# Will this change to a Trainium2 kernel pass its check?

The kernel runs 3 model parts in a row (pythia410, gru, glmedge) on the 8 cores of one Trainium2 chip. It is written with Tile and Bass and kept as a source tree under src/, which a build step joins into one file. The check builds it, runs it in the instruction-level simulator with the race detector on, and compares the outputs with a reference. The source before the change passes.

## The change

~~~diff
--- a/src/common/banks.py
+++ b/src/common/banks.py
@@ -1,5 +1,5 @@
 from src.common.types import BF16, F32, P
-BANKS = {"mm": 2, "attn": 2, "out": 1, "step": 1, "flip": 1, "warm": 1}
+BANKS = {"mm": 2, "attn": 3, "out": 1, "step": 1, "flip": 1}
 class Banks:
     def __init__(self, pool):
         self.pool = pool
--- a/src/common/warm.py
+++ b/src/common/warm.py
@@ -1,15 +1,9 @@
 from src.common.types import P
 EACH = 0.22
-LEAST = 0.6
-SHARE = 0.85
-class Warm:
-    def __init__(self, core):
-        self.core, self.bank = core, core.banks.take("warm", [P, 512])
-        self.zeros = core.tile("zeros", (512,))
-        core.dve.memset(self.zeros[:], 0.0)
-    def fill(self, gap):
-        if gap < LEAST:
-            return
-        for _ in range(int(gap * SHARE / EACH)):
-            self.core.pe.matmul(out=self.bank[:], lhsT=self.zeros[:, :P], rhs=self.zeros[:], start=True, stop=True)
+def warm_up(core, time):
+    zeros = core.tile("zeros", (512,))
+    bank = core.banks.take("attn", [P, 512], name="warm")
+    core.dve.memset(zeros[:], 0.0)
+    for _ in range(int(time / EACH)):
+        core.pe.matmul(out=bank[:], lhsT=zeros[:, :P], rhs=zeros[:], start=True, stop=True)
 
--- a/src/common/weave.py
+++ b/src/common/weave.py
@@ -19,7 +19,6 @@
         self.banks = {use: [0.0] * n for use, n in banks.items()}
         self.streams = []
         self.log = []
-        self.fill = None
     def add(self, name, stream, lead):
         self.streams.append([name, stream, lead, 0.0, next(stream, None)])
     def start(self, ready, piece):
@@ -46,7 +45,7 @@
             self.issue(best[2], best[1])
     def issue(self, s, at):
         name, stream, _, _, piece = s
-        t, pe = at, self.clock["pe"]
+        t = at
         for i, (engine, cost) in enumerate(piece.ops):
             t = max(t + HOP if i else t, self.clock[engine]) + cost
             self.clock[engine] = t
@@ -56,8 +55,6 @@
             free = self.banks[piece.bank]
             free[free.index(min(free))] = t
         self.log.append((at, t, name))
-        if self.fill and piece.ops[0][0] == "pe":
-            self.fill(at - pe)
         s[4] = next(stream, None)
         s[3] = first_end if piece.free else t
         for event in piece.gives:
--- a/src/glmedge/layer.py
+++ b/src/glmedge/layer.py
@@ -2,7 +2,7 @@
 from src.common.weave import Event, Piece
 from src.glmedge import attend, cache, config as c, norm, project, qkv, weights
 PER = 2
-GATHER = 4.5
+GATHER = 6.0
 class Layer:
     def __init__(self, core, plan):
         self.core, self.plan = core, plan
@@ -31,7 +31,7 @@
         norm.fetch(core, plan, y_mine)
         yield Piece("dve .4", needs=[there])
         y, square = norm.squares(core, plan.every)
-        yield Piece("pe .3 dve 1.3", bank="mm")
+        yield Piece("pe .3 dve 2.3", bank="mm")
         diagonal = column_scales(core, "glm", square[:], c.EPS)
         yield Piece("pe .1 dve .8", bank="mm")
         x = norm.scaled(core, plan, y, diagonal)
--- a/src/gru/layer.py
+++ b/src/gru/layer.py
@@ -2,7 +2,7 @@
 from src.common.weave import Event, Piece
 from src.gru import config as c, mlp, project, step
 BATCHES = ((0,), (1, 2), (3, 4), (5, 6), (7,))
-STATE, ROWS, FIRST = 3.6, 5.0, 5.0
+STATE, ROWS, FIRST = 6.5, 7.0, 5.0
 class Layer:
     def __init__(self, core, plan, groups):
         self.core, self.plan, self.groups = core, plan, groups
@@ -28,7 +28,7 @@
         x1, every = project.run(core, plan, b, steps, [self.half(self.groups[s // 2].odd[:], s) for s in steps])
         yield Piece("pe .45 dve 1.9", needs=[sent, *self.at_up[max(0, b - 1):b]], bank="mm")
         flat, square = mlp.center(core, every)
-        yield Piece("pe .3 dve 1.3", bank="mm")
+        yield Piece("pe .3 dve 2.3", bank="mm")
         diagonal = column_scales(core, "gru", square[:], c.EPS)
         yield Piece("pe .2 dve .25", bank="mm")
         scale = mlp.row_scales(core, diagonal)
--- a/src/pythia/streams.py
+++ b/src/pythia/streams.py
@@ -1,6 +1,6 @@
 from src.common.weave import Event, Piece
 from src.pythia import attend, combine, config as c, mlp, qkv, rope, rowmax
-FLAT, SHARES, ODD, FIRST = 6.0, 9.5, 5.5, 6.0
+FLAT, SHARES, ODD, FIRST = 7.0, 11.0, 8.0, 6.0
 def events(groups):
     for me in groups:
         for name in ("flat", "asked", "max", "hidden", "turned", "weighed", "mixed", "out", "shares", "total", "x", "sent"):
@@ -8,7 +8,7 @@
         me.at_half = [me.at_flat, me.at_flat] if me.g else [Event(), me.at_flat]
 def norms(norm, groups, at_mine, places):
     for t, loaded in enumerate([norm.at_first, norm.at_first, at_mine]):
-        yield Piece("dve 2.4", needs=[loaded])
+        yield Piece("dve 3.3", needs=[loaded])
         norm.stats(t)
         yield Piece("dve .55")
         norm.rows(t)
--- a/src/schedule.py
+++ b/src/schedule.py
@@ -1,7 +1,7 @@
 from src.common.banks import BANKS
 from src.common.core import Core
 from src.common.exchange import opened
-from src.common.warm import Warm
+from src.common.warm import warm_up
 from src.common.weave import Event, Lock, Piece, Weave
 from src.glmedge import cache, weights as glm_weights
 from src.glmedge.layer import Layer as Glm
@@ -48,7 +48,6 @@
         groups, gru, glm = self.groups, self.gru, self.glm
         last = groups[-1]
         weave, out_bank = Weave(BANKS), Lock()
-        weave.fill = self.warm.fill
         weave.clock.update(pe=BEGIN, act=ACT_BEGIN)
         self.streams = {
             "steps": gru.steps(),
@@ -74,8 +73,7 @@
         weave.run()
     def begin(self):
         core, py = self.core, self.py
-        self.warm = Warm(core)
-        self.warm.fill(BEGIN)
+        warm_up(core, BEGIN)
         self.norm.at_first = self.norm.fetch_first()
         self.rank = core.rank(core.sp)
         self.at_mine = self.norm.fetch_mine(self.rank)
~~~

## Review

The diff drops the "warm" bank of src/common/banks.py, raises "attn" from 2 to 3 and takes the warm-up tile from "attn". How does Banks turn these counts into PSUM tiles?

~~~text
$ cat -n src/common/banks.py | sed -n '1,40p'
1	from src.common.types import BF16, F32, P
2	BANKS = {"mm": 2, "attn": 2, "out": 1, "step": 1, "flip": 1, "warm": 1}
3	class Banks:
4	    def __init__(self, pool):
5	        self.pool = pool
6	    def take(self, use, shape, dtype=F32, name=None):
7	        return self.pool.tile(shape, dtype, name=name or use, tag=use, bufs=BANKS[use])
8	    def mm(self, *dims):
9	        return self.take("mm", [P, *dims])
10	    def flip(self, *dims):
11	        return self.take("flip", [P, *dims], BF16)
~~~

The diff moves the warm-up tile to the "attn" use in src/common/warm.py, and leaves open who else takes a bank. Which lines of src/ take banks, under which use and name, and which pieces of the weave name a bank?

~~~text
$ grep -rnE 'take\(|bank=|BANKS|banks\b.*=|warm' src
src/gru/step.py:6:    bank = core.banks.take("step", [P, 4, 2, c.SEQS], name="gates")
src/gru/layer.py:27:        yield Piece(f"pe {.35 * len(steps)} dve .5 pool .1", needs=needs, bank="mm", gives=[sent], lag=ROWS)
src/gru/layer.py:29:        yield Piece("pe .45 dve 1.9", needs=[sent, *self.at_up[max(0, b - 1):b]], bank="mm")
src/gru/layer.py:31:        yield Piece("pe .3 dve 1.3", bank="mm")
src/gru/layer.py:33:        yield Piece("pe .2 dve .25", bank="mm")
src/gru/layer.py:35:        yield Piece("pe 1.0 dve .8 pool .1", bank="mm", gives=[hid, self.at_up[b]], lag=ROWS)
src/gru/layer.py:37:        yield Piece("pe 1.0 dve .3", needs=[hid], bank="mm", gives=[self.at_down[b]])
src/gru/layer.py:43:        yield Piece("pe .1 act .3 pool .2", bank="flip", gives=[arrived], lag=FIRST)
src/gru/mlp.py:39:    bank = core.banks.take("flip", [n, 128], BF16, name="gru_rows_flip")
src/pythia/streams.py:16:            yield Piece("pe .7 act 1.0", bank="flip", gives=[groups[0].at_half[t]], free=True)
src/pythia/streams.py:18:    yield Piece("pe .7 act 1.1", bank="flip")
src/pythia/streams.py:30:            yield Piece("pe 1.6 dve .65", needs=[*at_qkv, me.at_half[t]], bank="mm", free=not t)
src/pythia/streams.py:34:        yield Piece("pe .45 dve .9", needs=[groups[me.g - 2].at_mixed] if me.g > 1 else (), bank="flip", gives=[me.at_asked])
src/pythia/streams.py:41:            yield me.piece("pe 2.2 act .65" if f else "pe 2.2 act 1.9", needs=needs, bank="mm", free=True, gives=[me.at_hidden] if last else ())
src/pythia/streams.py:47:            yield me.piece(f"pe {.08 + .27 * keys} dve {.12 + .5 * keys}", needs=[me.at_asked], bank="attn", free=True)
src/pythia/streams.py:49:        yield me.piece("dve .1 pe .3 dve .35", bank="flip", gives=[me.at_max])
src/pythia/streams.py:58:                yield me.piece("pe .5 act 1.9" if first else "pe .5 act .6", needs=[me.at_max, me.at_hidden], bank="attn", free=True,
src/pythia/streams.py:67:        yield me.piece("pe .15 act .4", bank="flip", gives=[me.at_mixed])
src/pythia/streams.py:73:            yield me.piece("pe 2.72 act .1 dve .7", needs=[me.at_mixed, me.at_hidden, at_down, *used], bank="mm", free=not b,
src/pythia/streams.py:89:        yield me.piece("pe .15 act .4 pool .2", needs=[me.at_total], bank="flip", gives=[arrived, me.at_sent], lag=FIRST)
src/pythia/rowmax.py:17:    bank = core.banks.take("attn", [P, PART], name="scores")
src/pythia/rowmax.py:29:    bank = core.banks.take("flip", [P, c.MY_HEADS, c.GROUP], BF16, name="neg_rows")
src/pythia/attend.py:10:    bank = core.banks.take("attn", [P, 2, c.GROUP], name="scores_t")
src/pythia/attend.py:29:        me.out = me.core.banks.take("out", [P, 2, c.MY_HEADS, c.HEAD + 1], name="py_out")
src/schedule.py:1:from src.common.banks import BANKS
src/schedule.py:4:from src.common.warm import Warm
src/schedule.py:23:    with tc.sbuf_pool(name="arena", bufs=1) as sbuf, tc.psum_pool(name="banks", bufs=1) as psum:
src/schedule.py:50:        weave, out_bank = Weave(BANKS), Lock()
src/schedule.py:51:        weave.fill = self.warm.fill
src/schedule.py:77:        self.warm = Warm(core)
src/schedule.py:78:        self.warm.fill(BEGIN)
src/schedule.py:98:        yield Piece("pe .3 dve .3", needs=[self.at_vec], bank="flip", gives=[self.at_gains])
src/schedule.py:103:        yield Piece("act 1.0 pe 1.6 act .5", bank="mm", gives=[self.at_qkv])
src/schedule.py:110:        yield Piece("pe 1.5 act .6", bank="mm", gives=[self.at_up])
src/schedule.py:113:        yield Piece("pe .6 dve .5", needs=[self.at_angles], bank="flip", gives=[self.at_rope])
src/schedule.py:117:        yield Piece("pe .8 act 1.4", needs=[self.at_cols], bank="flip", gives=[self.at_residual])
src/schedule.py:119:        yield Piece("pe .6 dve .7", needs=[self.at_gates], bank="flip")
src/schedule.py:121:        yield Piece("pe .2 dve 2.0 pe .6 dve .2", needs=[self.at_mlp], bank="mm", gives=[self.gru.at_ready])
src/schedule.py:124:        yield Piece("dve .5 pe .2 dve 1.6", needs=[self.at_glm], bank="mm", gives=[self.glm.at_ready])
src/common/sends.py:15:        arrived, sent = core.tc.alloc_semaphore(f"out{self.index}_{first}"), core.sent.take()
(66 lines in all)
~~~

The lines showed that Banks.take passes bufs=BANKS[use] to one tag per use, that attend.py 10 and rowmax.py 17 take "attn", and that schedule.py 23 opens the PSUM pool. The diff also changes weave costs and issue(). How does src/common/weave.py choose the emission order, and does a bank count or lag guard memory or only estimate time?

~~~text
$ cat -n src/common/weave.py | sed -n '1,75p'
1	HOP = 0.12
2	ENGINES = ("pe", "act", "dve", "pool", "sp")
3	AGE = 0.071
4	class Event:
5	    def __init__(self):
6	        self.at = None
7	class Lock:
8	    def __init__(self):
9	        self.held, self.at = False, 0.0
10	class Piece:
11	    def __init__(self, ops, needs=(), gives=(), lag=0.0, bank=None, free=False, hold=None, drop=None, lead=0.0):
12	        words = ops.split()
13	        self.ops = list(zip(words[::2], map(float, words[1::2])))
14	        self.needs, self.gives, self.lag, self.bank, self.free = needs, gives, lag, bank, free
15	        self.hold, self.drop, self.lead = hold, drop, lead
16	class Weave:
17	    def __init__(self, banks):
18	        self.clock = dict.fromkeys(ENGINES, 0.0)
19	        self.banks = {use: [0.0] * n for use, n in banks.items()}
20	        self.streams = []
21	        self.log = []
22	        self.fill = None
23	    def add(self, name, stream, lead):
24	        self.streams.append([name, stream, lead, 0.0, next(stream, None)])
25	    def start(self, ready, piece):
26	        if any(e.at is None for e in piece.needs) or (piece.hold and piece.hold.held):
27	            return None
28	        times = [ready, self.clock[piece.ops[0][0]], *(e.at for e in piece.needs)]
29	        if piece.bank:
30	            times.append(min(self.banks[piece.bank]))
31	        if piece.hold:
32	            times.append(piece.hold.at)
33	        return max(times)
34	    def run(self):
35	        while any(s[4] for s in self.streams):
36	            best = None
37	            for s in self.streams:
38	                at = self.start(s[3], s[4]) if s[4] else None
39	                if at is None:
40	                    continue
41	                ready = max([s[3], *(e.at for e in s[4].needs)])
42	                turn = at - s[2] - s[4].lead - AGE * (at - ready)
43	                if best is None or turn < best[0]:
44	                    best = (turn, at, s)
45	            assert best, ("streams wait for each other", [s[0] for s in self.streams if s[4]])
46	            self.issue(best[2], best[1])
47	    def issue(self, s, at):
48	        name, stream, _, _, piece = s
49	        t, pe = at, self.clock["pe"]
50	        for i, (engine, cost) in enumerate(piece.ops):
51	            t = max(t + HOP if i else t, self.clock[engine]) + cost
52	            self.clock[engine] = t
53	            if i == 0:
54	                first_end = t
55	        if piece.bank:
56	            free = self.banks[piece.bank]
57	            free[free.index(min(free))] = t
58	        self.log.append((at, t, name))
59	        if self.fill and piece.ops[0][0] == "pe":
60	            self.fill(at - pe)
61	        s[4] = next(stream, None)
62	        s[3] = first_end if piece.free else t
63	        for event in piece.gives:
64	            event.at = t + piece.lag
65	        if piece.hold:
66	            piece.hold.held = True
67	        if piece.drop:
68	            piece.drop.held, piece.drop.at = False, t + piece.lag
~~~

The earlier grep put the Weave and the warm-up call in src/schedule.py, lines 23 to 124. Which streams are woven, with which waits and locks between them, and does the warm-up precede the weave?

~~~text
$ cat -n src/schedule.py | sed -n '14,93p'
14	from src.pythia.plan import Group, Plan as PythiaPlan
15	EXCHANGES = 4 + 5 + 4 + 8 + 2 * len(BATCHES) + 2
16	BEGIN, ACT_BEGIN = 8.0, 5.5
17	LEADS = {
18	    "steps": -0.04, "sums": 0.79, "qkv weights": 1.89, "up weights": 1.67, "gru weights": 0.49, "attention": 0.62, "maxima": 0.68,
19	    "out": -0.22, "feed": 0.46, "up": -0.28, "norms": 1.78, "rope angles": 0.01, "late loads": -1.74, "batch0": 0.29,
20	    "glm": -0.09, "rows": 0.64, "keys": -0.49, "batch1": 0.47, "batch2": 0.02, "batch3": 0.13, "batch4": -0.12,
21	}
22	def run(tc, ins, outs):
23	    with tc.sbuf_pool(name="arena", bufs=1) as sbuf, tc.psum_pool(name="banks", bufs=1) as psum:
24	        with tc.manual_schedule():
25	            program = Program(Core(tc, ins, outs, sbuf, psum))
26	            with opened(program.core, program.places(), EXCHANGES):
27	                program.run()
28	class Program:
29	    def __init__(self, core):
30	        self.core = core
31	        self.py = PythiaPlan(core)
32	        self.groups = [Group(core, self.py, g) for g in range(py_config.GROUPS)]
33	        streams.events(self.groups)
34	        self.norm = Norm(core, self.groups)
35	        core.arena.span("glm_values", 24 * 512)
36	        self.gru = Gru(core, GruPlan(core), self.groups)
37	        self.glm = Glm(core, GlmPlan(core))
38	        for name in ("gains", "scaled", "qkv", "up", "rope", "residual", "cols", "gates", "mlp", "glm"):
39	            setattr(self, f"at_{name}", Event())
40	    def places(self):
41	        gru, glm = self.gru.plan, self.glm.plan
42	        return [*self.py.got, self.py.x_next, *gru.trail[1:], gru.every, *gru.all_hid, glm.every, glm.mix]
43	    def early_places(self):
44	        x_next, every = (tile[:].rearrange("p a r t -> p (a r t)") for tile in (self.py.x_next, self.gru.plan.every))
45	        return [*(tile[:].rearrange("p r i t -> p (r i t)") for tile in self.gru.plan.all_hid), every, x_next]
46	    def run(self):
47	        self.begin()
48	        groups, gru, glm = self.groups, self.gru, self.glm
49	        last = groups[-1]
50	        weave, out_bank = Weave(BANKS), Lock()
51	        weave.fill = self.warm.fill
52	        weave.clock.update(pe=BEGIN, act=ACT_BEGIN)
53	        self.streams = {
54	            "steps": gru.steps(),
55	            "sums": streams.sums(groups, self.at_residual),
56	            "attention": streams.attention(groups, out_bank),
57	            "maxima": streams.maxima(groups),
58	            "feed": streams.feed(groups, (self.at_qkv, self.at_scaled), self.at_rope),
59	            "out": streams.out(groups, self.at_down, gru.at_driven),
60	            "up": streams.up(groups, self.at_up),
61	            "qkv weights": self.qkv_weights(),
62	            "up weights": self.up_weights(),
63	            "rope angles": self.rope_angles(),
64	            "late loads": self.late_loads(weave),
65	            "gru weights": self.gru_weights(),
66	            "norms": streams.norms(self.norm, groups, self.at_mine, self.early_places()),
67	            "glm": glm.main(gru.at_down[0], lambda: gru.y_first, groups[-2].at_hidden, last.at_asked, last.at_hidden, self.rank, out_bank),
68	            "rows": streams.rows(groups),
69	            "keys": glm.turn_keys(self.at_up),
70	            **{f"batch{b}": gru.batch(b) for b in range(len(BATCHES))},
71	        }
72	        for name, stream in self.streams.items():
73	            weave.add(name, stream, LEADS[name])
74	        weave.run()
75	    def begin(self):
76	        core, py = self.core, self.py
77	        self.warm = Warm(core)
78	        self.warm.fill(BEGIN)
79	        self.norm.at_first = self.norm.fetch_first()
80	        self.rank = core.rank(core.sp)
81	        self.at_mine = self.norm.fetch_mine(self.rank)
82	        self.vec, self.rows, self.at_vec, self.at_qkv_raw, self.angles, self.at_angles = py_weights.fetch_first(core, py)
83	        self.at_up_raw = py_weights.fetch_up(core, py)
84	        self.at_down = py_weights.fetch_out(core, py)
85	    def late_loads(self, weave):
86	        core, gru = self.core, self.gru.plan
87	        yield Piece("sp 1.0", needs=[self.groups[-1].at_flat])
88	        core.sp.keepalive_nop([core.sp.lower_ap(self.groups[-1].flat[:])])
89	        now = {"now": weave.clock["sp"]}
90	        self.x_cols, _ = py_weights.fetch_my_columns(core, self.rank, event=self.at_cols, **now)
91	        yield Piece("sp 8.0")
92	        self.h0, _ = gru_weights.fetch_gates(core, gru, self.rank, event=self.at_gates, **now)
93	        yield Piece("sp 4.0")
~~~

The bank grep was cut at 40 of 66 lines and showed no line of src/glmedge. Which GLM lines take PSUM banks or sit in pieces with a bank, and which semaphores, waits and slot counts do src/glmedge files use under the changed GATHER lag?

~~~text
$ grep -rnE 'take\(|bank=|Piece\(|wait|semaphore|banks\.(mm|flip)|bufs|GATHER|gives|exchange|sends' src/glmedge
src/glmedge/norm.py:6:    core.exchange.gather(plan.every[:], y_mine[:], "R p i b -> S p R i b")
src/glmedge/layer.py:5:GATHER = 4.5
src/glmedge/layer.py:16:            yield Piece("pe .3 act 1.1", needs=there, bank="flip", gives=[self.at_keys] if last else ())
src/glmedge/layer.py:27:        yield Piece("sp 6.0", needs=[x_free, qkv_free, self.at_ready], gives=[loaded], lag=8.0)
src/glmedge/layer.py:29:        yield Piece("pool .1", needs=[at_first], gives=[there], lag=GATHER, free=True)
src/glmedge/layer.py:32:        yield Piece("dve .4", needs=[there])
src/glmedge/layer.py:34:        yield Piece("pe .3 dve 1.3", bank="mm")
src/glmedge/layer.py:36:        yield Piece("pe .1 dve .8", bank="mm")
src/glmedge/layer.py:40:            yield Piece("pe .45", needs=[loaded], free=h < c.Q_PER_KV, hold=None if h else out_bank)
src/glmedge/layer.py:41:            bank = bank or core.banks.take("out", [128, 5, c.MINE], name="glm_qk")
src/glmedge/layer.py:43:        yield Piece("dve .3 pe .1 dve .4", bank="mm", drop=out_bank)
src/glmedge/layer.py:47:            yield Piece("pe .85", needs=[self.at_keys], free=first + 6 < c.MINE)
src/glmedge/layer.py:48:            bank = bank or core.banks.take("attn", [c.ROWS, c.PAST + 1], name="glm_scores")
src/glmedge/layer.py:50:        yield Piece("dve .5 act .5 dve .7 pe .2 dve .3", bank="flip")
src/glmedge/layer.py:52:        yield Piece("pe .9 dve .15", bank="mm")
src/glmedge/layer.py:54:        yield Piece("pe 1.5 dve .15 pool .1", gives=[mixed], lag=GATHER, hold=out_bank, drop=out_bank)
src/glmedge/layer.py:56:        yield Piece("sp 6.0", needs=[flat_free], gives=[out_there], lag=4.0, free=True)
src/glmedge/layer.py:58:        yield Piece("pe 1.3 dve .15", needs=[mixed, out_there], bank="mm")
src/glmedge/layer.py:60:        yield Piece("pe .1 act .3 pool .2", bank="flip", gives=[arrived], lag=GATHER)
src/glmedge/layer.py:62:        yield Piece("sp .5", needs=[arrived])
src/glmedge/project.py:8:    core.exchange.gather(plan.mix[:], sent[:], "R p h b -> S p R h b")
src/glmedge/project.py:11:    bank = core.banks.mm(2, c.SEQS)
src/glmedge/project.py:20:    bank = core.banks.take("flip", [c.SEQS, 2, 128], BF16, name="glm_rows_flip")
src/glmedge/weights.py:18:    bank = core.banks.flip(c.BLOCKS)
src/glmedge/weights.py:29:    bank = core.banks.mm(512)
src/glmedge/cache.py:8:    raw = core.tile("glm_raw", (per, 2, 128), bufs=2)
src/glmedge/cache.py:12:    bank = core.banks.flip(per, 2, 128)
src/glmedge/attend.py:21:    bank = core.banks.flip(3, rows)
src/glmedge/attend.py:27:    bank = core.banks.take("out", [P, c.ROWS], name="glm_mix")
src/glmedge/qkv.py:9:    bank = core.banks.mm(5, c.MINE)
src/glmedge/qkv.py:14:    bank = core.banks.mm(128)
~~~

The grep answered that src/glmedge/layer.py 48 takes "glm_scores" from "attn" in a piece (47) that has no bank= and is repeated by a loop, while the weave only counts a bank for pieces that name one. How long does that tile stay in use, in which pieces, and can other streams emit between them?

~~~text
$ cat -n src/glmedge/layer.py | sed -n '8,66p'
8	        self.core, self.plan = core, plan
9	        self.at_ready, self.at_keys = Event(), Event()
10	    def turn_keys(self, start):
11	        core = self.core
12	        raw = [cache.fetch_keys(core, core.sp, b * PER, PER) for b in range(2)]
13	        for first in range(0, c.MINE, PER):
14	            last = first + PER == c.MINE
15	            there = [start] if first < 2 * PER else [loaded[first]]
16	            yield Piece("pe .3 act 1.1", needs=there, bank="flip", gives=[self.at_keys] if last else ())
17	            cache.turn_keys(core, self.plan, raw.pop(0), first, PER)
18	            if first == 0:
19	                loaded = {}
20	            if first + 2 * PER < c.MINE:
21	                raw.append(cache.fetch_keys(core, core.act, first + 2 * PER, PER))
22	                loaded[first + 2 * PER] = Event()
23	                loaded[first + 2 * PER].at = 0.0
24	    def main(self, at_first, y_first, x_free, qkv_free, flat_free, rank, out_bank):
25	        core, plan = self.core, self.plan
26	        loaded, there, mixed, out_there, arrived = (Event() for _ in range(5))
27	        yield Piece("sp 6.0", needs=[x_free, qkv_free, self.at_ready], gives=[loaded], lag=8.0)
28	        weights.fetch(core, "in", core.sp, ((plan.w_q, "w_q"), (plan.w_k, "w_k"), (plan.w_v, "w_v")))
29	        yield Piece("pool .1", needs=[at_first], gives=[there], lag=GATHER, free=True)
30	        y_mine = y_first()
31	        norm.fetch(core, plan, y_mine)
32	        yield Piece("dve .4", needs=[there])
33	        y, square = norm.squares(core, plan.every)
34	        yield Piece("pe .3 dve 1.3", bank="mm")
35	        diagonal = column_scales(core, "glm", square[:], c.EPS)
36	        yield Piece("pe .1 dve .8", bank="mm")
37	        x = norm.scaled(core, plan, y, diagonal)
38	        bank = None
39	        for h in range(c.Q_PER_KV + 1):
40	            yield Piece("pe .45", needs=[loaded], free=h < c.Q_PER_KV, hold=None if h else out_bank)
41	            bank = bank or core.banks.take("out", [128, 5, c.MINE], name="glm_qk")
42	            qkv.head(core, plan, x, h, bank)
43	        yield Piece("dve .3 pe .1 dve .4", bank="mm", drop=out_bank)
44	        qkv.turn(core, plan, bank)
45	        bank = None
46	        for first in range(0, c.MINE, 6):
47	            yield Piece("pe .85", needs=[self.at_keys], free=first + 6 < c.MINE)
48	            bank = bank or core.banks.take("attn", [c.ROWS, c.PAST + 1], name="glm_scores")
49	            attend.scores(core, plan, bank, range(first, first + 6))
50	        yield Piece("dve .5 act .5 dve .7 pe .2 dve .3", bank="flip")
51	        turned = attend.weights(core, plan, bank)
52	        yield Piece("pe .9 dve .15", bank="mm")
53	        v = qkv.value(core, plan, x)
54	        yield Piece("pe 1.5 dve .15 pool .1", gives=[mixed], lag=GATHER, hold=out_bank, drop=out_bank)
55	        project.send(core, plan, attend.mix(core, plan, v, turned))
56	        yield Piece("sp 6.0", needs=[flat_free], gives=[out_there], lag=4.0, free=True)
57	        weights.fetch_out(core, plan, core.sp, rank)
58	        yield Piece("pe 1.3 dve .15", needs=[mixed, out_there], bank="mm")
59	        out = project.run(core, plan, y_mine[:].rearrange("p i b -> p (i b)"))
60	        yield Piece("pe .1 act .3 pool .2", bank="flip", gives=[arrived], lag=GATHER)
61	        project.emit(core, out)
62	        yield Piece("sp .5", needs=[arrived])
63	        core.collected[2].store(0, c.SEQS)
~~~

The weave lines showed that bank counts and lags are estimates that order emission. The bank grep showed "attn" at src/pythia/attend.py 10. Which instructions write and read "scores_t", and does that tile outlive its piece?

~~~text
$ cat -n src/pythia/attend.py | sed -n '1,50p'
1	from src.common.matmul import accumulate
2	from src.common.transpose import flip
3	from src.common.types import ALU, F32, FN, P
4	from src.pythia import config as c
5	def weigh(me, r, h):
6	    core, keys, consts = me.core, me.plan.heads.keys, me.core.consts
7	    if h == 0:
8	        me.weights[r] = me.tile("weights", c.MY_HEADS, 2, c.GROUP, bufs=3)
9	    out = me.weights[r]
10	    bank = core.banks.take("attn", [P, 2, c.GROUP], name="scores_t")
11	    for i in range(2):
12	        block = r + i
13	        mine = slice(128 if block == me.last_block else 0, c.GROUP)
14	        t = block - 2 * me.g
15	        if t >= 0:
16	            cols = slice(t * 128, t * 128 + 128)
17	            accumulate(core, bank[:, i, cols], [(consts.ident, consts.before_keys), (keys[:, h, block * 128:block * 128 + 128], me.queries[:, h, cols])])
18	            mine = slice(cols.stop, c.GROUP)
19	        if mine.start < mine.stop:
20	            accumulate(core, bank[:, i, mine], [(keys[:, h, block * 128:block * 128 + 128], me.queries[:, h, mine])])
21	    if r == 2 * me.g:
22	        core.act.activation(out=out[:, h, 0, :], in_=bank[:, 0, :], func=FN.Exp, scale=c.SCALE)
23	        core.act.activation(out=out[:, h, 1, 128:], in_=bank[:, 1, 128:], func=FN.Exp, scale=c.SCALE)
24	    else:
25	        core.act.activation(out=out[:, h], in_=bank[:], func=FN.Exp, scale=c.SCALE)
26	def mix(me, r):
27	    w = me.weights.pop(r)
28	    if r == 0:
29	        me.out = me.core.banks.take("out", [P, 2, c.MY_HEADS, c.HEAD + 1], name="py_out")
30	    for block in (r, r + 1):
31	        for t in range(2):
32	            for h in range(c.MY_HEADS) if block <= 2 * me.g + t else ():
33	                me.core.pe.matmul(out=me.out[:, t, h, :], lhsT=w[:, h, block - r, t * 128:t * 128 + 128], rhs=me.plan.values[:, block, h, :],
34	                                  start=(block, t, h) == (0, 0, 0), stop=(block, t, h) == (me.last_block, 1, c.MY_HEADS - 1))
35	def divide(me):
36	    inverse = me.tile("inverse", 2, c.MY_HEADS, 1, dtype=F32)
37	    me.mix = me.tile("mix", 2, c.MY_HEADS, c.HEAD)
38	    me.core.dve.reciprocal(out=inverse[:], in_=me.out[:, :, :, c.HEAD:])
39	    me.core.dve.tensor_tensor(out=me.mix[:], in0=me.out[:, :, :, :c.HEAD], in1=inverse[:].to_broadcast((P, 2, c.MY_HEADS, c.HEAD)), op=ALU.mult)
40	def turn(me):
41	    me.mix_t = me.tile("mix_t", c.GROUP, bufs=2)
42	    bank = me.core.banks.flip(2, 128)
43	    flip(me.core, [(bank[:, t, :], me.mix[:, t].rearrange("p h e -> p (h e)")) for t in range(2)])
44	    me.core.act.copy(out=me.mix_t[:], in_=bank[:].rearrange("p t m -> p (t m)"))
~~~

The bank grep also showed "attn" at src/pythia/rowmax.py 17. How long does that "scores" tile live, which engine reads it last, and does anything after the piece use it?

~~~text
$ cat -n src/pythia/rowmax.py | sed -n '1,40p'
1	from src.common.matmul import accumulate
2	from src.common.types import ALU, BF16, F32, FREE, P
3	from src.pythia import config as c
4	PART = 512
5	def n_keys(me, t):
6	    return (2 * me.g + t + 1) * 128
7	def parts(me):
8	    return [(t, part, h) for t in range(2) for part in range(-(-n_keys(me, t) // PART)) for h in range(c.MY_HEADS)]
9	def part(me, t, part, h):
10	    core, keys, consts = me.core, me.plan.heads.keys[:c.HEAD], me.core.consts
11	    first, last = part * PART, min(n_keys(me, t), part * PART + PART)
12	    if (t, part, h) == (0, 0, 0):
13	        me.tops = me.tile("tops", 2, c.MY_HEADS, 3, dtype=F32, bufs=2)
14	    diagonal = last == n_keys(me, t)
15	    split = last - 128 if diagonal else last
16	    q = me.queries[:c.HEAD, h, t * 128:t * 128 + 128]
17	    bank = core.banks.take("attn", [P, PART], name="scores")
18	    if split > first:
19	        accumulate(core, bank[:, :split - first], [(q, keys[:, h, first:split])])
20	    if diagonal:
21	        accumulate(core, bank[:, split - first:last - first], [(q, keys[:, h, split:last]), (consts.ident, consts.keys_after)])
22	    core.dve.tensor_reduce(out=me.tops[:, t, h, part:part + 1], in_=bank[:, :last - first], axis=FREE, op=ALU.max)
23	def rows(me):
24	    core = me.core
25	    neg = me.tile("neg", 2, c.MY_HEADS, bufs=2)
26	    for t in range(2):
27	        n = -(-n_keys(me, t) // PART)
28	        core.dve.tensor_reduce(out=neg[:, t, :], in_=me.tops[:, t, :, :n], axis=FREE, op=ALU.max, negate=True)
29	    bank = core.banks.take("flip", [P, c.MY_HEADS, c.GROUP], BF16, name="neg_rows")
30	    for h in range(c.MY_HEADS):
31	        for t in range(2):
32	            core.pe.transpose(out=bank[0:1, h, t * 128:t * 128 + 128], in_=neg[:, t, h:h + 1], identity=core.consts.ident)
33	    core.dve.tensor_copy(out=me.queries[c.HEAD:c.HEAD + 1], in_=bank[0:1])
~~~

Three takes of "attn" are known from the bank grep and the grep of src/glmedge, and src/schedule.py 24 sets manual_schedule. How do the libraries place a tile under a tag with bufs slots, and what happens when a slot is taken again while its former tile is still used?

~~~text
$ grep -rnE 'bufs|manual_schedule|slot|evict|release' docs
(library or docs, not printed)
~~~

The docs lines described bufs as copies that can exist at once, but did not show which slot a new take gets. Open from layer.py 46-51: "glm_scores" spans several pieces the weave does not count. How does the library pick a slot for a tag, and what does a take wait for?

~~~text
$ grep -rnE '(rotat|round.robin|oldest|least recent|next_slot|slot_idx|release_tile|tile_release|same tag|\btag\b.*(slot|buf|wait|releas))' lib/concourse
(library or docs, not printed)
~~~

The matches did not state which slot a take gets; they pointed to lib/concourse/tile_autobufs.py 3321, on what an allocation of a capped tag waits for. Does allocation i of a tag wait for the release of one fixed earlier tile, or for any release, with "glm_scores" still live?

~~~text
$ cat -n lib/concourse/tile_autobufs.py | sed -n '3310,3385p'
(library or docs, not printed)
~~~

For a capped tag, that auto-bufs pass counts the tiles that have writers and a release. Where they outnumber the cap K, it ties the writers of allocation i (in order of start, counted from 0, from i = K on) to release i-K in order of end, if that release ends no later than the allocation starts; a writer in an arm exclusive with the release is left out. Likely the pool of this kernel acts alike, which was not seen. Still open: SBUF reuse under the new emission order. Which src lines place tiles or set bufs, and does anything else use warm or fill?

~~~text
$ grep -rnE '[Ww]arm|\.fill|zeros|def tile|def span|offset=|bufs=' src
src/main.py:7:def tile_stack_pythia410_gru_glmedge_kernel(tc, ins, outs):
src/gru/step.py:14:        return core.tile(f"gru_{name}", dims, dtype, bufs=2)
src/gru/mlp.py:14:    scale = core.tile("gru_row_scale", (diagonal.shape[1],), F32, bufs=2, room=c.BATCH)
src/gru/mlp.py:19:    hid = core.tile("gru_hid", (2, rows), bufs=2, room=2 * c.BATCH)
src/gru/mlp.py:22:        pre = core.tile("gru_pre", (rows,), F32, bufs=2, room=c.BATCH)
src/gru/mlp.py:33:    y = core.tile("gru_y", (rows,), bufs=2, room=c.BATCH)
src/gru/mlp.py:38:    rows = core.tile("gru_rows_mine", (128,), bufs=2, rows=n)
src/gru/project.py:7:    x1 = core.tile("gru_x1", (n, c.SEQS), F32, bufs=3, room=c.BATCH, within="py_wide")
src/gru/project.py:12:    sent = core.tile("gru_x1_sent", (n * c.SEQS,), bufs=2, room=c.BATCH)
src/gru/plan.py:5:        def tile(name, *dims, **how):
src/pythia/norm.py:10:        self.x = [core.tile("py_x", (c.DIM,), bufs=3) for _ in range(3)]
src/pythia/mlp.py:7:        me.hid = me.tile("hid", c.FF_BLOCKS, c.GROUP, bufs=2)
src/pythia/rowmax.py:13:        me.tops = me.tile("tops", 2, c.MY_HEADS, 3, dtype=F32, bufs=2)
src/pythia/rowmax.py:25:    neg = me.tile("neg", 2, c.MY_HEADS, bufs=2)
src/pythia/plan.py:7:        def tile(name, *dims, **how):
src/pythia/plan.py:32:    def tile(self, name, *dims, **how):
src/pythia/attend.py:8:        me.weights[r] = me.tile("weights", c.MY_HEADS, 2, c.GROUP, bufs=3)
src/pythia/attend.py:41:    me.mix_t = me.tile("mix_t", c.GROUP, bufs=2)
src/pythia/combine.py:11:    me.y = me.tile("y", c.GROUP, bufs=3)
src/pythia/combine.py:23:    me.odd = me.tile("odd", 128, bufs=4)
src/pythia/qkv.py:8:        me.qk = me.tile("qk", 2, 4, c.HEAD, bufs=2)
src/schedule.py:4:from src.common.warm import Warm
src/schedule.py:23:    with tc.sbuf_pool(name="arena", bufs=1) as sbuf, tc.psum_pool(name="banks", bufs=1) as psum:
src/schedule.py:51:        weave.fill = self.warm.fill
src/schedule.py:77:        self.warm = Warm(core)
src/schedule.py:78:        self.warm.fill(BEGIN)
src/common/warm.py:5:class Warm:
src/common/warm.py:7:        self.core, self.bank = core, core.banks.take("warm", [P, 512])
src/common/warm.py:8:        self.zeros = core.tile("zeros", (512,))
src/common/warm.py:9:        core.dve.memset(self.zeros[:], 0.0)
src/common/warm.py:14:            self.core.pe.matmul(out=self.bank[:], lhsT=self.zeros[:, :P], rhs=self.zeros[:], start=True, stop=True)
src/common/arena.py:10:    def span(self, name, size, over=None, within=None):
src/common/arena.py:24:    def tile(self, name, dims, dtype=BF16, bufs=1, over=None, within=None, rows=P, room=0):
src/common/arena.py:30:        return self.pool.tile([rows, *dims], dtype, name=name, tag=name, bufs=bufs, offset=first)
src/common/banks.py:2:BANKS = {"mm": 2, "attn": 2, "out": 1, "step": 1, "flip": 1, "warm": 1}
src/common/banks.py:7:        return self.pool.tile(shape, dtype, name=name or use, tag=use, bufs=BANKS[use])
src/common/weave.py:22:        self.fill = None
src/common/weave.py:59:        if self.fill and piece.ops[0][0] == "pe":
src/common/weave.py:60:            self.fill(at - pe)
src/common/norms.py:6:    stats, both = core.tile(f"{name}_stats", (2, 6), F32, bufs=2), core.tile(f"{name}_both", (2,), F32, bufs=2)
(44 lines in all)
~~~

The lines showed that the hits for warm, Warm and .fill lie in schedule.py, warm.py, weave.py and banks.py, each edited by the diff, and that arena.py 30 gives tiles a fixed offset. Still open: "glm_scores" across pieces if slots rotate strictly, and SBUF slots such as "weights" or "hid" under the new order. PSUM stays at eight slots. Does the changed kernel pass the check?

## Verdict

1. The change removes the fillers and "warm" bank, gives "attn" a third slot, and retunes weave estimates, so emission order likely changes.
2. PSUM space: 2+2+1+1+1+1 slots before, 2+3+1+1+1 after, both eight. "warm" and rowmax.py 17 both take 512 F32 per partition, so the "attn" slot needs no growth from "warm".
3. Warm tile: matmuls write it before the weave starts (schedule.py 47-52); no reader appears in the diff. The grep for warm and fill showed no user outside the edited files.
4. Weave: events and the lock (weave.py 26) still gate emission; costs and lags move its estimated times, and through them the order. Complete coverage of remote arrivals by semaphores was not read and is weighed as open.
5. Weightiest risk: layer.py 47-51 keeps "glm_scores" in "attn" across pieces the weave does not count, so other streams may emit between. attend.py 10-25 and rowmax.py 17-22 each finish their tile within one call. Three "attn" slots exist. With strictly rotating slots, a third intervening take would have to wait for "glm_scores" and could deadlock; tile_autobufs.py 3353-3359 suggests counting releases instead, but the pool's own choice was not read. Open, likely harmless.
6. SBUF reuse, such as "weights" with bufs=3 and "hid" with bufs=2, relies on events not all read; likely unchanged, but open.
7. No hazard was seen to fire: likely passes.

Forecast: passes.

## The check

~~~text
tile_stack_pythia410_gru_glmedge.py: 45 modules, 1407 lines
Relative error of output 0 in the simulator: 3.653e-03
Relative error of output 1 in the simulator: 4.902e-03
Relative error of output 2 in the simulator: 6.004e-03
1 passed
~~~

## What the pass rests on

The check passed, so no open hazard fired; that does not show why. Candidates are the third "attn" slot beside "glm_scores" and the lock out_bank for the single "out" slot. The bank grep showed "attn" pieces at src/pythia/streams.py 47 and 58, and src/schedule.py 56 hands out_bank to attention. From which piece to which does attention hold out_bank, and what does it wait for?

~~~text
$ cat -n src/pythia/streams.py | sed -n '36,82p'
36	def up(groups, at_up):
37	    for me in groups:
38	        needs = [me.at_flat, at_up] + ([groups[me.g - 1].at_weighed] if me.g else []) + ([groups[me.g - 2].at_out] if me.g > 1 else [])
39	        for f in range(0, c.FF_BLOCKS, 2):
40	            last = f == c.FF_BLOCKS - 2
41	            yield me.piece("pe 2.2 act .65" if f else "pe 2.2 act 1.9", needs=needs, bank="mm", free=True, gives=[me.at_hidden] if last else ())
42	            mlp.up(me, f)
43	def maxima(groups):
44	    for me in groups:
45	        for t, part, h in rowmax.parts(me):
46	            keys = min(rowmax.PART, rowmax.n_keys(me, t) - part * rowmax.PART) / rowmax.PART
47	            yield me.piece(f"pe {.08 + .27 * keys} dve {.12 + .5 * keys}", needs=[me.at_asked], bank="attn", free=True)
48	            rowmax.part(me, t, part, h)
49	        yield me.piece("dve .1 pe .3 dve .35", bank="flip", gives=[me.at_max])
50	        rowmax.rows(me)
51	def attention(groups, out_bank):
52	    for me in groups:
53	        weighed, blocks = {}, range(0, 2 * me.g + 2, 2)
54	        for r in blocks:
55	            weighed[r] = Event()
56	            for h in range(c.MY_HEADS):
57	                first = r == 0 and h == 0
58	                yield me.piece("pe .5 act 1.9" if first else "pe .5 act .6", needs=[me.at_max, me.at_hidden], bank="attn", free=True,
59	                            gives=([weighed[r]] + [me.at_weighed] * (r == blocks[-1])) if h else ())
60	                attend.weigh(me, r, h)
61	            if r:
62	                yield me.piece("pe .3", needs=[weighed[r - 2]], free=True, hold=out_bank if r == 2 else None)
63	                attend.mix(me, r - 2)
64	        yield me.piece("pe .3 dve .55", needs=[weighed[blocks[-1]]], hold=None if me.g else out_bank, drop=out_bank)
65	        attend.mix(me, blocks[-1])
66	        attend.divide(me)
67	        yield me.piece("pe .15 act .4", bank="flip", gives=[me.at_mixed])
68	        attend.turn(me)
69	def out(groups, at_down, at_driven):
70	    for me in groups:
71	        for b in (0, 4):
72	            used = [at_driven[me.g - 2]] if b and me.g > 1 else []
73	            yield me.piece("pe 2.72 act .1 dve .7", needs=[me.at_mixed, me.at_hidden, at_down, *used], bank="mm", free=not b,
74	                           gives=[me.at_out] if b else ())
75	            mlp.out(me, b)
76	        two_back = groups[me.g - 2] if me.g > 1 else None
77	        yield me.piece("pool .1", needs=[two_back.at_x if two_back else groups[-1].at_flat], gives=[me.at_shares], lag=SHARES)
78	        combine.send(me, two_back.x_next if two_back else groups[-1].flat[:])
79	def sums(groups, at_residual):
80	    for me in groups:
81	        yield me.piece("dve 3.4" if me.g < 4 else "pe 1.1 dve .5", needs=[me.at_shares, at_residual, *([groups[me.g - 3].at_sent] if me.g > 2 else [])], gives=[me.at_total])
82	        combine.total(me)
~~~

The glm lines in layer.py 39-51 loop over c.Q_PER_KV and c.MINE, and attention's takes depend on c.MY_HEADS and c.GROUPS; these sizes have not been printed. How many pieces does each hold span?

~~~text
$ grep -rnE '\b(MINE|Q_PER_KV|MY_HEADS|GROUPS|GROUP|PAST|ROWS|KV_HEADS|SEQS)\b.*= ' src
src/gru/config.py:2:DIM, STEPS, SEQS, MLP = 1024, 8, 64, 2048
src/gru/config.py:3:ROWS = STEPS * SEQS
src/gru/layer.py:5:STATE, ROWS, FIRST = 6.5, 7.0, 5.0
src/pythia/config.py:3:GROUP = 256
src/pythia/config.py:4:GROUPS = TOKENS // GROUP
src/pythia/config.py:7:MY_HEADS = 2
src/pythia/attend.py:32:            for h in range(c.MY_HEADS) if block <= 2 * me.g + t else ():
src/glmedge/config.py:2:DIM, SEQS, PAST, HEAD, KV, Q_PER_KV = 2048, 48, 256, 128, 4, 4
src/glmedge/config.py:3:MINE = SEQS // 2
src/glmedge/config.py:4:ROWS = MINE * Q_PER_KV
src/glmedge/attend.py:6:        core.pe.matmul(out=bank[:], lhsT=plan.queries[:, b * c.ROWS:(b + 1) * c.ROWS], rhs=plan.keys[:, b, :], start=b == 0, stop=b == c.MINE - 1)
~~~

Attention holds out_bank from its mix to its divide, and c.MINE is 24, so the glm loop has four pieces; whether takes fall between them was not shown. A surer ground is space: the diff gives warm's slot to "attn". Do the libraries round each PSUM slot to a whole bank, and refuse a ninth?

~~~text
$ grep -rnE '(psum|PSUM).*(bank|2048|2 ?KiB|round|align|pad|overflow|exceed|fit|out of)' lib/concourse/tile.py
(library or docs, not printed)
~~~

The match did not state the rounding or the refusal; it pointed to lib/concourse/tile.py 2716, a function that works out how many PSUM banks the pools leave free. What unit does that count use, and does a pool's tag hold its slots for the whole pool, whatever is live?

~~~text
$ cat -n lib/concourse/tile.py | sed -n '2690,2750p'
(library or docs, not printed)
~~~

The lines showed a count in whole banks over the current size of each PSUM pool not yet released, not whether every slot is rounded or how a tag holds its slots. The chosen ground is therefore the warm-up tile sharing the tag "attn", which keeps PSUM at eight slots. Does giving the tile its own slot beside three "attn" slots overfill PSUM?

The change affords a third "attn" slot because the warm-up tile now borrows that tag rather than holding a bank of its own. The eight slots are 2 mm, 3 attn, 1 out, 1 step and 1 flip. Restoring the tag "warm" with one slot, while "attn" stays at three, takes away just that sharing. The ninth slot should likely overfill PSUM, and the build should fail for lack of space in the pool "banks", before any core runs.

~~~diff
--- a/src/common/banks.py
+++ b/src/common/banks.py
@@ -1,5 +1,5 @@
 from src.common.types import BF16, F32, P
-BANKS = {"mm": 2, "attn": 3, "out": 1, "step": 1, "flip": 1}
+BANKS = {"mm": 2, "attn": 3, "out": 1, "step": 1, "flip": 1, "warm": 1}
 class Banks:
     def __init__(self, pool):
         self.pool = pool
--- a/src/common/warm.py
+++ b/src/common/warm.py
@@ -2,7 +2,7 @@
 EACH = 0.22
 def warm_up(core, time):
     zeros = core.tile("zeros", (512,))
-    bank = core.banks.take("attn", [P, 512], name="warm")
+    bank = core.banks.take("warm", [P, 512], name="warm")
     core.dve.memset(zeros[:], 0.0)
     for _ in range(int(time / EACH)):
         core.pe.matmul(out=bank[:], lhsT=zeros[:, :P], rhs=zeros[:], start=True, stop=True)
~~~

Likely out of memory at the build: the PSUM pool "banks" needs a ninth slot where eight are likely available, so the kernel should be refused before the simulator starts, with no output compared.

~~~text
tile_stack_pythia410_gru_glmedge.py: 45 modules, 1407 lines
src/main.py:8: in tile_stack_pythia410_gru_glmedge_kernel
src/schedule.py:23: in schedule__run
E   ValueError: Not enough space for pool "banks" with 18 kb per partition, max_allocated=0 in MemoryType.PSUM. There was 8 banks left
E     Pool allocated at src/schedule.py:23
1 failed
~~~

## Why

In src/common/banks.py the change raises "attn" from two slots to three and drops "warm"; in src/common/warm.py the warm-up tile now takes an "attn" slot. The counts 2+3+1+1+1 therefore still add up to eight, and the check passed. The try gave that tile its own "warm" slot again beside three "attn" slots, and the build refused pool "banks": 18 kb per partition, with 8 banks left. This bears out that dropping "warm" made the space for the third slot. The runs do not isolate why the changed emission estimates are safe, nor what keeps "glm_scores" in src/glmedge/layer.py, held in "attn" across several pieces, or the reuse of SBUF tiles in order. Here slot counts adding up to eight held, before and after the change, while a ninth slot was refused.

Read before the verdict: src/common/banks.py:1-40, src/common/weave.py:1-75, src/schedule.py:14-93, src/glmedge/layer.py:8-66, src/pythia/attend.py:1-50, src/pythia/rowmax.py:1-40, lib/concourse/tile_autobufs.py:3310-3385.
